# Will this change to a Trainium2 kernel pass its check?

The kernel runs 3 model parts in a row (vith, minicpm2, bitnet) on the 8 cores of one Trainium2 chip. It is written with Tile and Bass and kept as a source tree under src/, which a build step joins into one file. The check builds it, runs it in the instruction-level simulator with the race detector on, and compares the outputs with a reference. The source before the change passes.

## The change

~~~diff
--- a/src/bitnet/cache.py
+++ b/src/bitnet/cache.py
@@ -1,6 +1,6 @@
 from src.bitnet.config import E, PAIRS
 from src.common import transpose
-from src.common.group import BULK
+from src.common.group import MIDDLE
 from src.common.kit import ALU
 from src.common.weave_cost import pe
 def turn(k):
@@ -9,7 +9,7 @@
     k.kept["b.kT"] = kT
     for n, first in enumerate(range(0, PAIRS, 8)):
         count = min(8, PAIRS - first)
-        ps = transpose.blocks(k, BULK, [kn[:, p // 2, E * (p % 2) : E * (p % 2) + E] for p in range(first, first + count)])
+        ps = transpose.blocks(k, MIDDLE, [kn[:, p // 2, E * (p % 2) : E * (p % 2) + E] for p in range(first, first + count)])
         to = kT[:, 128 * first : 128 * (first + count)].rearrange("e (m p r) -> e m r p", p=128, r=2)
         transpose.copy(k, "act" if n % 2 else "dve", to, ps[:].rearrange("e (m r) p -> e m r p", r=2))
         yield pe(count, 128)
--- a/src/common/down.py
+++ b/src/common/down.py
@@ -15,8 +15,8 @@
             yield pe(c.tiles, 2 * c.e)
         x = k.traffic.piece([got[n]])
         x.scatter(got[n][:], part[:], "R (S u) (o f) -> S (o u) R f", o=8)
-        x.arrive(g.n == 1)
-    yield Wait(LANDED if g.n == 1 else BIG)
+        x.arrive(g.leads)
+    yield Wait(LANDED if g.leads else BIG)
 def sum_shares(k, c, g, x1):
     nc, got = k.nc, k.kept[f"{c.tag}.got{g.tag}"]
     y = k.kept[f"{c.tag}.y{g.tag}"] = k.sbuf(f"{c.tag}.y{g.tag}", [128, g.n, c.e])
@@ -26,7 +26,7 @@
             nc.tensor.matmul(ps[:], k.ident[:], got[t][:, r, :], start=r == 0, stop=r == 7)
         nc.vector.scalar_tensor_tensor(out=y[:, t, :], in0=ps[:], scalar=c.branch, in1=x1[:, t, :], op0=ALU.mult, op1=ALU.add)
         yield pe(8, c.e)
-def deliver(k, c, g, out):
+def deliver(k, c, g, n):
     whole = k.traffic.whole[c.tag]
     y, lo = k.kept[f"{c.tag}.y{g.tag}"], 128 * g.first
     rows = whole[lo : lo + g.tokens, :]
@@ -35,7 +35,7 @@
         owner.gather_rows(x, rows[128 * t : 128 * t + 128, :], y[:, t, :])
     x.arrive()
     for l in range(2):
-        to, from_ = owner.eighths(out[lo : lo + g.tokens, :], False), owner.eighths(rows, True)
+        to, from_ = owner.eighths(k.outs[n][lo : lo + g.tokens, :], False), owner.eighths(rows, True)
         k.nc.sync.dma_start(out=to[:, :, l, :], in_=from_[:, :, l, :])
     yield 0.0
 
--- a/src/common/exchange.py
+++ b/src/common/exchange.py
@@ -1,10 +1,10 @@
 from contextlib import contextmanager
 from src.common.weave_cost import LANDED
 CHIP = [list(range(8))]
-PIECES = 34
+PIECES = 38
 OWN_TIME = 1.7
 HELD_BACK = 9
-SLOTS = {"f": (7680, 6144), "b": (9216, 9216)}
+SLOTS = {"f": (7680, 6144), "m": (6144, 6144), "l": (3072, 3072)}
 HELD = {"x": 3072}
 WHOLE = {"v": (512, 1280), "m": (512, 1536)}
 _BYTES = {**{f"{c}{n}": size for c, sizes in SLOTS.items() for n, size in enumerate(sizes)}, **HELD}
--- a/src/common/group.py
+++ b/src/common/group.py
@@ -12,6 +12,9 @@
     def n(self):
         return len(self.tiles)
     @property
+    def leads(self):
+        return self.tag == "f"
+    @property
     def first(self):
         return self.tiles[0]
     @property
@@ -19,5 +22,7 @@
         return 128 * len(self.tiles)
 ALL = Group("a", (0, 1, 2, 3), (0, 1, 2, 3, 4, 5, 6, 7))
 FAST = Group("f", (0,), (0, 1, 2))
-BULK = Group("b", (1, 2, 3), (3, 4, 5, 6, 7))
+MIDDLE = Group("m", (1, 2), (3, 4, 5))
+LAST = Group("l", (3,), (6, 7))
+GROUPS = (FAST, MIDDLE, LAST)
 
--- a/src/common/owner.py
+++ b/src/common/owner.py
@@ -10,7 +10,7 @@
     k.kept[f"{c.tag}.mixg{g.tag}"] = mixg
     x = k.traffic.piece([mixg])
     x.scatter(mixg[:], mix[:], "R (S u) i f -> S (R u) i f")
-    x.arrive(g.n == 1)
+    x.arrive(g.leads)
 def turned_mix(k, c, g):
     mz, mixg = k.kept[f"{c.tag}.mz{g.tag}"], k.kept[f"{c.tag}.mixg{g.tag}"]
     for t in range(g.n):
@@ -39,7 +39,7 @@
     out = k.kept[key][:, 8 * t : 8 * t + 8, :]
     x = k.traffic.piece([out])
     x.gather(out, hT[:].rearrange("p f u -> p (f u)"), "R p c -> S p R c")
-    x.arrive(g.n == 1)
+    x.arrive(g.leads)
 def tokens(g, gathered, f):
     return gathered[:, :, 16 * f : 16 * f + 16]
 def gather_rows(x, out, rows):
--- a/src/minicpm2/attention.py
+++ b/src/minicpm2/attention.py
@@ -1,10 +1,12 @@
 from src.common import owner, softmax
+from src.common.group import GROUPS
 from src.common.kit import ACT
 from src.common.weave import Wait
 from src.common.weave_cost import OUT, pe
 from src.minicpm2.config import AUG, CFG, MINE, SCALE, WIDTH
 def run(k, g):
     nc, q, kk, v = k.nc, k.kept["m.q"], k.kept["m.k"], k.kept["m.v"]
+    yield from k.stream.need(*(f"m.kv{o.tag}" for o in GROUPS if o.first <= g.first))
     yield Wait(OUT)
     negmax = k.sbuf(f"m.negmax{g.tag}", [128, g.n, MINE])
     mix = k.sbuf(f"m.mix{g.tag}", [128, g.n, MINE * WIDTH])
--- a/src/minicpm2/mlp.py
+++ b/src/minicpm2/mlp.py
@@ -6,7 +6,7 @@
 def run(k, g):
     yield from k.stream.need("m.wg", "m.wu", "m.wdown")
     nc, h, ws = k.nc, k.kept[f"m.h2g{g.tag}"], (k.kept["m.wg"], k.kept["m.wu"])
-    yield Wait(LANDED if g.n == 1 else BIG)
+    yield Wait(LANDED if g.leads else BIG)
     hid = k.sbuf(f"m.hid{g.tag}", [128, MT, g.tokens])
     for m in range(MT):
         both = []
--- a/src/minicpm2/plan.py
+++ b/src/minicpm2/plan.py
@@ -1,7 +1,7 @@
-from src.common.group import BULK, FAST
+from src.common.group import GROUPS
 from src.minicpm2.config import COLS, D, KT, MINE, MT, WIDTH
 E = D // 8
-BOTH = lambda s: (f"{s}.f", f"{s}.b")
+ALL = lambda s: tuple(f"{s}.{g.tag}" for g in GROUPS)
 def _group(g):
     t, n = g.tag, g.n
     enter, qkv, att, mid, mlp = ((f"m.{s}.{t}",) for s in ("in", "qkv", "att", "mid", "mlp"))
@@ -11,7 +11,7 @@
         *[(f"m.{s}{j}{t}", n * b, qkv) for s, b in (("raw", 256), ("ra", 512), ("rb", 512)) for j in range(2)], (f"m.vT{t}", n * 256, qkv),
         (f"m.negmax{t}", n * MINE * 2, att), (f"m.rs{t}", MINE * 4, att), *[(f"m.p{j}{t}", 4 * MINE * 256, att) for j in range(2)],
         (f"m.mix{t}", n * COLS * 2, mlp), (f"m.mixg{t}", n * E * 2, mid), (f"m.mz{t}", n * KT * 96, mid),
-        (f"m.x1{t}", n * E * 4, ("b.norm",) if t == "f" else ("m.out.b",)),
+        (f"m.x1{t}", n * E * 4, ("b.norm",) if t == "f" else (f"m.out.{t}",)),
         (f"m.n2s{t}", 2 * n * 4, mid), (f"m.n2j{t}", E * 4, mid), (f"m.n2h{t}", n * E * 2, mid),
         *[(f"m.h2T{t}{i}", KT * 32, (f"out.m{t}",)) for i in range(n)],
         *[(f"m.silu{j}{t}", n * 512, mlp) for j in range(2)], (f"m.hid{t}", MT * n * 256, mlp),
@@ -19,11 +19,11 @@
         (f"m.y{t}", n * E * 2, ("end",)),
     ]
 REGIONS = [
-    *[(f"m.w{n}", KT * c * 2, BOTH("m.qkv")) for n, c in (("q", COLS), ("k", WIDTH), ("v", WIDTH))],
-    *[(f"m.{n}{s}", 4 * w * 2, ("turns",)) for n in ("cos", "sin") for s, w in (("", 32), ("4", 128))], ("m.turn", 2048, BOTH("m.qkv")),
-    ("m.q", 4 * MINE * 256, BOTH("m.att")), ("m.k", 1024, BOTH("m.att")), ("m.v", 4 * (WIDTH + 1) * 2, BOTH("m.att")),
-    ("m.wo", KT * D * 2, BOTH("m.mid")),
-    ("m.wg", KT * 960, BOTH("m.mlp")), ("m.wu", KT * 960, BOTH("m.mlp")), ("m.wdown", MT * D * 2, BOTH("m.mlp")),
-    *_group(FAST), *_group(BULK),
+    *[(f"m.w{n}", KT * c * 2, ALL("m.qkv")) for n, c in (("q", COLS), ("k", WIDTH), ("v", WIDTH))],
+    *[(f"m.{n}{s}", 4 * w * 2, ("turns",)) for n in ("cos", "sin") for s, w in (("", 32), ("4", 128))], ("m.turn", 2048, ALL("m.qkv")),
+    ("m.q", 4 * MINE * 256, ALL("m.att")), ("m.k", 1024, ALL("m.att")), ("m.v", 4 * (WIDTH + 1) * 2, ALL("m.att")),
+    ("m.wo", KT * D * 2, ALL("m.mid")),
+    ("m.wg", KT * 960, ALL("m.mlp")), ("m.wu", KT * 960, ALL("m.mlp")), ("m.wdown", MT * D * 2, ALL("m.mlp")),
+    *[r for g in GROUPS for r in _group(g)],
 ]
 
--- a/src/minicpm2/qkv.py
+++ b/src/minicpm2/qkv.py
@@ -27,7 +27,7 @@
 def run(k, g):
     nc, h = k.nc, k.kept[f"m.h1g{g.tag}"]
     yield from k.stream.need("m.wq", "m.wk", "m.wv", "m.turn")
-    yield Wait(LANDED if g.n == 1 else BIG)
+    yield Wait(LANDED if g.leads else BIG)
     wq, wk, wv = (k.kept[f"m.w{n}"] for n in "qkv")
     for t, parts in ((1, ((0, wq, 128), (64, wk, 0))), (0, ((0, wq, 0), (64, wq, 64)))):
         ps = k.bank(g, [128, g.tokens])
@@ -46,4 +46,5 @@
     yield pe(KT, g.tokens)
     pt = transpose.blocks(k, g, [vT[:WIDTH, 128 * i : 128 * i + 128] for i in range(g.n)], rows=WIDTH)
     transpose.copy(k, "dve", k.kept["m.v"][:, g.first : g.first + g.n, 0:WIDTH], pt[:])
+    k.kept[f"m.kv{g.tag}"] = True
 
--- a/src/minicpm2/rotation.py
+++ b/src/minicpm2/rotation.py
@@ -1,5 +1,5 @@
 from src.common import transpose
-from src.common.group import BULK
+from src.common.group import MIDDLE
 from src.common.kit import ALU
 def load(k):
     for name in ("cos", "sin"):
@@ -14,6 +14,6 @@
         nc.gpsimd.tensor_scalar(out=raw["sin"][:, :, j, :], in0=raw["sin"][:, :, j, :], scalar1=-1.0, scalar2=None, op0=ALU.mult)
     turn = k.kept["m.turn"] = k.sbuf("m.turn", [128, 2, 512])
     for n, name in enumerate(("cos", "sin")):
-        ps = transpose.blocks(k, BULK, [raw[name][:, i, :, :].rearrange("p j e -> p (j e)") for i in range(4)])
+        ps = transpose.blocks(k, MIDDLE, [raw[name][:, i, :, :].rearrange("p j e -> p (j e)") for i in range(4)])
         transpose.copy(k, "act", turn[:, n, :], ps[:].rearrange("p i t -> p (i t)"))
 
--- a/src/schedule.py
+++ b/src/schedule.py
@@ -1,3 +1,4 @@
+from functools import partial
 from src.bitnet import attention as b_attention
 from src.bitnet import cache as b_cache
 from src.bitnet import config as b_config
@@ -8,7 +9,7 @@
 from src.bitnet import qkv as b_qkv
 from src.bitnet import weights as b_weights
 from src.common import consts, down, exchange, owner, widen
-from src.common.group import BULK, FAST
+from src.common.group import FAST, GROUPS, LAST, MIDDLE
 from src.common.weave import weave
 from src.minicpm2 import attention as m_attention
 from src.minicpm2 import config as m_config
@@ -33,7 +34,7 @@
 OWN_BYTES = 2 * sum(n // 8 for _, n in OWN_ROWS)
 ALWAYS = [("c.ident", 256), ("c.ident32", 512), ("c.ones", 256), ("c.cols", 512), ("c.eps", 32), ("c.masks", 512), ("c.swap", 256),
           ("c.unit", 512), ("c.own", OWN_BYTES), ("c.widen", 10 * 256), ("c.packed", 4 * sum(n // 128 for _, n in PACKED))]
-LONG = ["b.turn", "m.turn", "m.q", "m.k", "m.v", "v.mzf", "v.mzb", "v.xresf", "v.xresb", "v.qk", "v.v"]
+LONG = ["b.turn", "m.turn", "m.q", "m.k", "m.v", *[f"v.{n}{g.tag}" for g in GROUPS for n in ("mz", "xres")], "v.qk", "v.v"]
 FIRST = [("c.cols16", 256), ("c.eighths", OWN_BYTES), ("c.spread", 256), ("c.packed16", 2 * sum(n // 128 for _, n in PACKED))]
 REGIONS = [*[(n, b, ("end",)) for n, b in ALWAYS], *[(n, b, ("prepare",)) for n, b in FIRST], *v_plan.REGIONS, *m_plan.REGIONS, *b_plan.REGIONS, *exchange.REGIONS]
 def _start(k):
@@ -47,7 +48,7 @@
     columns = consts.load_columns(k, "c.cols", COLUMNS, k.nc.gpsimd)
     m_rotation.load(k)
     k.packed.update(consts.packed_columns(k, "c.packed", PACKED, k.nc.gpsimd))
-    for g in (FAST, BULK):
+    for g in GROUPS:
         owner.blank_mix(k, v_config.CFG, g)
     m_qkv.prepare(k)
     k.kept["widen"] = widen.prepare(k, "c.widen", v_config.D, m_config.D)
@@ -57,37 +58,35 @@
     k.kept["prepare"] = own, columns
 def _prepare(k):
     own, columns = k.kept["prepare"]
-    k.own = consts.own_rows(k, BULK, OWN_ROWS, own)
+    k.own = consts.own_rows(k, MIDDLE, OWN_ROWS, own)
     v_weights.residual(k)
-    k.cols = consts.columns(k, "c.cols", BULK, *columns)
+    k.cols = consts.columns(k, "c.cols", MIDDLE, *columns)
     yield 0.5
 def _prepare_rotations(k):
     b_cache.rotation(k)
     m_rotation.prepare(k)
     yield 1.0
-F, B = (FAST,), (BULK,)
 LOG = False
 LEAD = [
-    ("v.att.f", v_attention.run, F), ("v.mid.f", v_mid.run, F), ("v.mlp.f", v_mlp.run, F),
-    ("m.in.f", m_enter.run, F), ("m.qkv.f", m_qkv.run, F), ("m.att.f", m_attention.run, F), ("m.mid.f", m_mid.run, F), ("m.mlp.f", m_mlp.run, F),
+    ("v.att.f", v_attention.run, (FAST,)), ("v.mid.f", v_mid.run, (FAST,)), ("v.mlp.f", v_mlp.run, (FAST,)),
+    ("m.in.f", m_enter.run, (FAST,)), ("m.qkv.f", m_qkv.run, (FAST,)), ("m.att.f", m_attention.run, (FAST,)),
+    ("m.mid.f", m_mid.run, (FAST,)), ("m.mlp.f", m_mlp.run, (FAST,)),
     ("b.norm", b_norm.run, ()), ("b.qkv", b_qkv.run, ()), ("b.attn", b_attention.run, ()), ("b.oproj", b_oproj.run, ()),
     ("b.up", b_mlp.up, ()), ("b.down", b_mlp.down, ()),
 ]
-FILL = [
-    ("prepare", _prepare, ()), ("v.att.b", v_attention.run, B), ("turns", _prepare_rotations, ()), ("v.mid.b", v_mid.run, B),
-    ("v.mlp.b", v_mlp.run, B), ("m.in.b", m_enter.run, B),
-    ("b.keys", b_cache.turn, ()), ("m.qkv.b", m_qkv.run, B), ("m.att.b", m_attention.run, B),
-    ("out.vf", down.deliver, None), ("out.vb", down.deliver, None),
-    ("m.mid.b", m_mid.run, B), ("m.mlp.b", m_mlp.run, B), ("m.out.b", m_mlp.out, B),
-    ("out.mf", down.deliver, None), ("out.mb", down.deliver, None),
-]
+def _fill(g, before, between):
+    t, a = g.tag, (g,)
+    return [
+        *before, (f"v.att.{t}", v_attention.run, a), (f"v.mid.{t}", v_mid.run, a), (f"v.mlp.{t}", v_mlp.run, a), (f"m.in.{t}", m_enter.run, a),
+        *between, (f"m.qkv.{t}", m_qkv.run, a), (f"m.att.{t}", m_attention.run, a), (f"m.mid.{t}", m_mid.run, a), (f"m.mlp.{t}", m_mlp.run, a),
+        (f"m.out.{t}", m_mlp.out, a), (f"out.m{t}", down.deliver, (m_config.CFG, g, 1)),
+    ]
+MIDDLE_CHAIN = _fill(MIDDLE, [("prepare", _prepare, ())], [("b.keys", b_cache.turn, ()), ("out.vf", down.deliver, (v_config.CFG, FAST, 0))])
+LAST_CHAIN = _fill(LAST, [("turns", _prepare_rotations, ())], [("out.vm", down.deliver, (v_config.CFG, MIDDLE, 0)), ("out.vl", down.deliver, (v_config.CFG, LAST, 0))])
+LAST_CHAIN.append(("out.mf", down.deliver, (m_config.CFG, FAST, 1)))
 LOADS = [*v_weights.LOADS, *m_weights.LOADS, *b_weights.LOADS]
-OUT = {"out.vf": (v_config.CFG, FAST, 0), "out.vb": (v_config.CFG, BULK, 0), "out.mf": (m_config.CFG, FAST, 1), "out.mb": (m_config.CFG, BULK, 1)}
-def _made(k, stage, function, args):
-    if args is None:
-        c, g, n = OUT[stage]
-        return stage, lambda: function(k, c, g, k.outs[n])
-    return stage, lambda: function(k, *args)
+def _chain(k, stages):
+    return [(stage, partial(function, k, *args)) for stage, function, args in stages]
 def run(k):
     log = []
     def over(stage):
@@ -96,7 +95,7 @@
     with k.tc.manual_schedule(), exchange.traffic(k):
         _start(k)
         over("start")
-        weave([[_made(k, *s) for s in LEAD], [_made(k, *s) for s in FILL]], over, k.stream.pump, v_start.SPAN, log)
+        weave([_chain(k, c) for c in (LEAD, MIDDLE_CHAIN, LAST_CHAIN)], over, k.stream.pump, v_start.SPAN, log)
     if LOG:
         print(log)
 
--- a/src/vith/mlp.py
+++ b/src/vith/mlp.py
@@ -6,7 +6,7 @@
 def run(k, g):
     yield from k.stream.need("v.wup", "v.wdown")
     nc, h, w = k.nc, k.kept[f"v.h2g{g.tag}"], k.kept["v.wup"]
-    yield Wait(LANDED if g.n == 1 else BIG)
+    yield Wait(LANDED if g.leads else BIG)
     hid = k.sbuf(f"v.hid{g.tag}", [128, MT, g.tokens])
     for m in range(MT):
         ps = k.bank(g, [128, g.tokens])
--- a/src/vith/plan.py
+++ b/src/vith/plan.py
@@ -1,7 +1,7 @@
-from src.common.group import BULK, FAST
+from src.common.group import GROUPS
 from src.vith.config import COLS, D, KT, MINE, MT, WIDTH
 E = D // 8
-BOTH = lambda s: (f"{s}.f", f"{s}.b")
+ALL = lambda s: tuple(f"{s}.{g.tag}" for g in GROUPS)
 def _group(g):
     t, n = g.tag, g.n
     att, mid, mlp = ((f"{s}.{t}",) for s in ("v.att", "v.mid", "v.mlp"))
@@ -22,8 +22,8 @@
     *[(f"v.hT{i}", 2 * D, ("start",)) for i in range(4)],
     *[(f"v.w{n}", KT * COLS * 2, ("start",)) for n in "qkv"], ("v.bv", COLS * 2, ("start",)), ("v.xres", 4 * E * 2, ("prepare",)),
     *[(f"v.tok{i}", 2 * COLS * 2, ("start",)) for i in range(2)],
-    ("v.qk", 4 * 1024, BOTH("v.att")), ("v.v", 4 * MINE * (WIDTH + 1) * 2, BOTH("v.att")),
-    ("v.wo", KT * D * 2, BOTH("v.mid")), ("v.wup", KT * MT * 256, BOTH("v.mlp")), ("v.wdown", MT * D * 2, BOTH("v.mlp")),
-    *_group(FAST), *_group(BULK),
+    ("v.qk", 4 * 1024, ALL("v.att")), ("v.v", 4 * MINE * (WIDTH + 1) * 2, ALL("v.att")),
+    ("v.wo", KT * D * 2, ALL("v.mid")), ("v.wup", KT * MT * 256, ALL("v.mlp")), ("v.wdown", MT * D * 2, ALL("v.mlp")),
+    *[r for g in GROUPS for r in _group(g)],
 ]
 
--- a/src/vith/weights.py
+++ b/src/vith/weights.py
@@ -1,5 +1,5 @@
 import concourse.bass as bass
-from src.common.group import BULK, FAST, place
+from src.common.group import GROUPS, place
 from src.common.kit import ALU, F32
 from src.common.stream import Load
 from src.vith.config import CFG
@@ -18,7 +18,7 @@
         nc.gpsimd.dma_start(out=raw[at : at + 16, :, :], in_=src)
 def residual(k):
     nc, e, raw = k.nc, CFG.e, k.kept["v.xres"]
-    for g in (FAST, BULK):
+    for g in GROUPS:
         t = k.kept[f"v.xres{g.tag}"] = k.sbuf(f"v.xres{g.tag}", [128, g.n, e], F32)
         bias = k.own["vith_b_o"].unsqueeze(1).to_broadcast([128, g.n, e])
         nc.gpsimd.tensor_tensor(out=t[:], in0=raw[:, g.first : g.first + g.n, :], in1=bias, op=ALU.add)
~~~

## Review

The change splits the group tagged b into MIDDLE and LAST. How does src/common/exchange.py hand out slots, pieces and semaphores?

~~~text
$ cat -n src/common/exchange.py | sed -n '1,80p'
1	from contextlib import contextmanager
2	from src.common.weave_cost import LANDED
3	CHIP = [list(range(8))]
4	PIECES = 34
5	OWN_TIME = 1.7
6	HELD_BACK = 9
7	SLOTS = {"f": (7680, 6144), "b": (9216, 9216)}
8	HELD = {"x": 3072}
9	WHOLE = {"v": (512, 1280), "m": (512, 1536)}
10	_BYTES = {**{f"{c}{n}": size for c, sizes in SLOTS.items() for n, size in enumerate(sizes)}, **HELD}
11	REGIONS = [(f"x.{name}", size, ("end",)) for name, size in _BYTES.items()]
12	class Traffic:
13	    def __init__(self, k):
14	        self.k, self.taken, self.open, self.turn = k, 0, [], dict.fromkeys(SLOTS, 1)
15	        self.slots = {name: k.sbuf(f"x.{name}", [128, size // 2]) for name, size in _BYTES.items()}
16	        self.whole = {name: k.nc.dram_tensor(f"{name}_whole", list(shape), k.bf16) for name, shape in WHOLE.items()}
17	        self.outs = [*(t[:] for t in self.slots.values()), *(t[:, :] for t in self.whole.values())]
18	    def receive(self, chain, shapes):
19	        self.turn[chain] = turn = 1 - self.turn[chain]
20	        views, at = [], 0
21	        for shape in shapes:
22	            n = 1
23	            for m in shape[1:]:
24	                n *= m
25	            view = self.slots[f"{chain}{turn}"][:, at : at + n]
26	            views.append(view if len(shape) == 2 else view.rearrange("p (a b) -> p a b", a=shape[1]))
27	            at += (n + 15) // 16 * 16
28	        return views
29	    def piece(self, outs):
30	        one = Piece(self.k, self.handle, *self.handle.sems[2 * self.taken : 2 * self.taken + 2], list(outs))
31	        self.taken += 1
32	        self.open.append(one)
33	        if len(self.open) > HELD_BACK:
34	            self.open.pop(0).settle()
35	        return one
36	    def give_back(self, regions):
37	        late = [one for one in self.open if any(one.reads(r) for r in regions)]
38	        for one in late:
39	            one.settle()
40	        self.open = [one for one in self.open if one not in late]
41	    def close(self):
42	        for one in self.open:
43	            one.settle()
44	class Piece:
45	    def __init__(self, k, handle, landed, sent, outs):
46	        self.k, self.handle, self.landed, self.sent, self.outs = k, handle, landed, sent, outs
47	        self.due, self.sources, self.each = 0, [], k.nc.gpsimd.remote_dma_broadcast_local_sem_inc
48	    def _send(self, out, in_, **word):
49	        self.due += self.handle.remote_dma_broadcast_einops(out, in_, remote_sem=self.landed, local_sem=self.sent, **word)
50	        self.sources.append(in_)
51	    def gather(self, out, in_, pattern, **sizes):
52	        self._send(out, in_, repeat=pattern, sizes=sizes or None)
53	    def scatter(self, out, in_, pattern, **sizes):
54	        self._send(out, in_, rearrange=pattern, sizes=sizes or None)
55	    def arrive(self, lead=False):
56	        self.handle.wait_inc(self.landed, self.due, acquire=self.outs)
57	        if lead:
58	            self.k.stream.hold(self.outs[0], LANDED)
59	        else:
60	            self.k.stream.busy(OWN_TIME * len(self.sources))
61	    def settle(self):
62	        self.handle.wait_inc(self.sent, len(self.sources) * self.each, acquire_for_writing=self.sources, block_collective=True)
63	    def reads(self, region):
64	        return any(s.tensor.name.startswith(region.replace(".", "_") + "_") for s in self.sources)
65	@contextmanager
66	def traffic(k):
67	    k.traffic = Traffic(k)
68	    with k.tc.collective(replica_groups=CHIP, shared_outs=k.traffic.outs, sems=2 * PIECES) as k.traffic.handle:
69	        yield
70	        k.traffic.close()
~~~

Each chain letter has two alternating slots, and there are 2 * PIECES semaphores (exchange.py lines 19 and 68). In the change LEAD, MIDDLE_CHAIN and LAST_CHAIN are run together by weave. How does src/common/weave.py choose the next chain and end stages?

~~~text
$ cat -n src/common/weave.py | sed -n '1,80p'
1	class Wait:
2	    def __init__(self, us):
3	        self.us = us
4	class _Chain:
5	    def __init__(self, stages, over, now):
6	        self.stages, self.over, self.ready, self.name, self.steps = list(stages), over, now, None, None
7	    @property
8	    def alive(self):
9	        return self.steps is not None or bool(self.stages)
10	    def step(self, now):
11	        if self.steps is None:
12	            self.name, make = self.stages.pop(0)
13	            self.steps = make()
14	        try:
15	            got = next(self.steps)
16	        except StopIteration:
17	            self.steps = None
18	            self.over(self.name)
19	            return now
20	        if isinstance(got, Wait):
21	            self.ready = now + got.us
22	            return now
23	        self.ready = now + got
24	        return self.ready
25	def weave(chains, over, tick, now, log=None):
26	    chains = [_Chain(c, over, now) for c in chains]
27	    while alive := [c for c in chains if c.alive]:
28	        ready = [c for c in alive if c.ready <= now]
29	        if not ready:
30	            now = min(c.ready for c in alive)
31	            continue
32	        tick(now)
33	        now = ready[0].step(now)
34	        if log is not None:
35	            log.append((round(now, 1), ready[0].name))
36	    return now
~~~

weave.py lines 28 to 33 step the first ready chain in list order. Hazards to follow: slot reuse, semaphore count, arena space, cross-chain kept keys, PSUM banks. What does need() in src/common/stream.py wait on?

~~~text
$ cat -n src/common/stream.py | sed -n '1,80p'
1	from src.common.weave import Wait
2	RING = 20
3	PART = 330_000
4	AHEAD = 4
5	SPARE = 27 * 1024
6	RATE = 250_000
7	EARLY = 4.0
8	class Load:
9	    def __init__(self, region, kind, *args, **more):
10	        self.region, self.kind, self.args, self.more = region, kind, args, more
11	class Stream:
12	    def __init__(self, k, loads):
13	        self.k, self.count, self.pending = k, 0, list(loads)
14	        self.ring = [k.tc.alloc_semaphore(f"load{n}") for n in range(RING)]
15	        self.clock, self.now, self.ready = 0.0, 0.0, {}
16	    def pump(self, now, until=None):
17	        self.now = now
18	        while self.clock <= (now + EARLY if until is None else until):
19	            if not self.pending or not self.k.arena.fits(self.pending[0].region, SPARE):
20	                return
21	            x = self.pending.pop(0)
22	            tile, parts = getattr(self, x.kind)(x.region, *x.args, **x.more)
23	            self.send(tile, parts)
24	            size = 0
25	            for out, _ in parts:
26	                size += 2 * out.shape[0] * out.shape[1] * out.shape[2]
27	            self.clock = max(self.clock, now) + size / RATE
28	            self.k.kept[x.region], self.ready[x.region] = tile, self.clock + 2.0
29	    def hold(self, buffer, us):
30	        self.clock = max(self.clock, self.now + us)
31	        sp = self.k.nc.sync
32	        sp.keepalive_nop([sp.lower_ap(buffer)])
33	    def busy(self, us):
34	        self.clock = max(self.clock, self.now) + us
35	    def need(self, *regions):
36	        while any(r not in self.k.kept for r in regions):
37	            yield Wait(0.5)
38	        late = max(self.ready.get(r, 0.0) for r in regions) - self.now
39	        if late > 0:
40	            yield Wait(late)
41	    def send(self, tile, parts):
42	        sp, first = self.k.nc.sync, self.count
43	        assert len(parts) <= RING - AHEAD
44	        self.count += len(parts)
45	        done = {(self.ring[n % RING], 16): [tile] for n in range(first, self.count)}
46	        with self.k.tc.tile_critical(name=f"load_{first}", done=done):
47	            for n, (out, in_) in enumerate(parts, first):
48	                m = n - AHEAD
49	                if m >= first:
50	                    sp.wait_ge(self.ring[m % RING], 16)
51	                elif m >= 0:
52	                    sp.wait_ge(self.ring[m % RING], 16 * (m // RING + 1))
53	                sp.dma_start(out=out, in_=in_).then_inc(self.ring[n % RING], 16)
54	    def by_core(self, region, name, rows, tiles):
55	        w = self.k.ins[name]
56	        t = self._tile(region, [rows, 8 * tiles, w.shape[1]])
57	        src = w[:, :].rearrange("(r p m) c -> p r m c", p=rows, m=tiles)
58	        return t, [(t[:rows, tiles * r : tiles * r + tiles, :], src[:, r, :, :]) for r in range(8)]
59	    def keys(self, region, name):
60	        rows = self.k.ins[name][:, :, :, :].rearrange("j h s e -> (j h s) e")
61	        return self._whole(region, rows.rearrange("(m p r) e -> p m (r e)", p=128, r=2))
62	    def values(self, region, name):
63	        return self._whole(region, self.k.ins[name][:, :, :, :].rearrange("j h s e -> s (j h) e"))
64	    def natural(self, region, name, rows=128):
65	        return self._whole(region, self.k.ins[name][:, :].rearrange("(t p) c -> p t c", p=rows))
66	    def packed(self, region, name):
67	        return self._whole(region, self.k.ins[name][:, :].rearrange("(p t) c -> p t c", p=128))
68	    def grouped(self, region, name):
69	        w = self.k.ins[name]
70	        d, n = w.shape
71	        nb = d // 256
72	        t, parts = self._tile(region, [128, 2 * nb, n]), []
73	        for l in range(2):
74	            src = w[d // 2 * l : d // 2 * (l + 1), :].rearrange("(p b) c -> p b c", b=nb)
75	            parts += self._by_tiles(t[:, nb * l : nb * l + nb, :], src)
76	        return t, parts
77	    def _whole(self, region, src):
78	        t = self._tile(region, list(src.shape))
79	        return t, self._by_tiles(t[: src.shape[0]], src)
80	    def _tile(self, region, shape):
~~~

need() polls k.kept for the key and waits on a load time (stream.py lines 35 to 40), so the new m.kv keys are met once qkv.py sets them. Where are over, reserve, fits, sbuf and the psum bank defined?

~~~text
$ grep -rnE 'def (over|reserve|fits|sbuf|bank|place|take|receive|blocks|give|copy|settle)|arena|\.bank\(|receive\(|k\.psum|tile_pool|\.piece\(' src
src/main.py:2:from src.common.arena import Arena, Banks
src/main.py:9:    with tc.sbuf_pool(name="arena", bufs=1) as sbuf, tc.psum_pool(name="banks", bufs=1) as psum:
src/minicpm2/mlp.py:14:            ps = k.bank(g, [128, g.tokens])
src/minicpm2/attention.py:14:            ps = k.bank(g, [128, 512])
src/minicpm2/attention.py:25:            ps = k.bank(g, [128, MINE, 128])
src/minicpm2/attention.py:32:        ps = k.bank(g, [128, MINE, WIDTH + 1])
src/minicpm2/qkv.py:17:    swapped = k.bank(g, [128, g.tokens])
src/minicpm2/qkv.py:33:        ps = k.bank(g, [128, g.tokens])
src/minicpm2/qkv.py:41:    ps = k.bank(g, [128, g.tokens])
src/schedule.py:93:    def over(stage):
src/schedule.py:94:        k.arena.over(stage, k.traffic.give_back)
src/schedule.py:95:    k.arena.reserve([n for n, *_ in (*exchange.REGIONS, *ALWAYS)] + LONG)
src/common/down.py:6:    got = k.kept[f"{c.tag}.got{g.tag}"] = k.traffic.receive(g.tag, [[128, 8, c.e]] * g.n)
src/common/down.py:10:            ps = k.bank(g, [128, 2, c.e])
src/common/down.py:16:        x = k.traffic.piece([got[n]])
src/common/down.py:24:        ps = k.bank(g, [128, c.e])
src/common/down.py:33:    x = k.traffic.piece([rows])
src/common/transpose.py:2:def blocks(k, g, parts, rows=128):
src/common/transpose.py:3:    ps = k.bank(g, [128, len(parts), rows], BF16)
src/common/transpose.py:8:def copy(k, engine, out, in_):
src/common/owner.py:9:    [mixg] = k.traffic.receive(g.tag, [[128, g.n, c.e]])
src/common/owner.py:11:    x = k.traffic.piece([mixg])
src/common/owner.py:23:        ps = k.bank(g, [128, c.e])
src/common/owner.py:36:        [k.kept[key]] = k.traffic.receive(g.tag, [[128, g.n * 8, c.kt * 16]])
src/common/owner.py:40:    x = k.traffic.piece([out])
src/common/kit.py:6:    def __init__(self, tc, ins, outs, arena, banks):
src/common/kit.py:8:        self.arena, self.banks = arena, banks
src/common/kit.py:11:    def sbuf(self, region, shape, dtype=BF16):
src/common/kit.py:12:        return self.arena.tile(region, shape, dtype)
src/common/kit.py:13:    def bank(self, g, shape, dtype=F32):
src/common/arena.py:20:    def fits(self, region, spare):
src/common/arena.py:24:    def reserve(self, regions):
src/common/arena.py:37:    def over(self, stage, before):
src/common/stream.py:19:            if not self.pending or not self.k.arena.fits(self.pending[0].region, SPARE):
src/common/stream.py:81:        return self.k.arena.tile(region, shape, self.k.bf16, top=True)
src/common/widen.py:32:    ps = k.bank(g, [128, out.shape[-1]])
src/common/consts.py:52:    ps = k.bank(g, [128, 128], BF16)
src/common/consts.py:71:        ps = k.bank(g, [128, n])
src/common/exchange.py:18:    def receive(self, chain, shapes):
src/common/exchange.py:36:    def give_back(self, regions):
(78 lines in all)
~~~

The definitions are in src/common/arena.py lines 20 to 37 and src/common/kit.py lines 11 to 13. How are regions placed and freed?

~~~text
$ cat -n src/common/arena.py | sed -n '1,80p'
1	from concourse import mybir
2	USABLE = 206 * 1024
3	BANK = 2048
4	class Arena:
5	    def __init__(self, pool, regions):
6	        self.pool, self.count, self.peak = pool, 0, 0
7	        self.live = {}
8	        self.size = {name: (size + 31) // 32 * 32 for name, size, _ in regions}
9	        self.open = {name: {*last} for name, _, last in regions}
10	        assert len(self.size) == len(regions), "a region is listed twice"
11	    def _place(self, size, top):
12	        taken = sorted(self.live.values())
13	        gaps, at = [], 0
14	        for o, n in [*taken, (USABLE, 0)]:
15	            if o - at >= size:
16	                gaps.append((at, o))
17	            at = max(at, o + n)
18	        assert gaps, f"no room for {size} bytes in {sorted((o, n, r) for r, (o, n) in self.live.items())}"
19	        return gaps[-1][1] - size if top else gaps[0][0]
20	    def fits(self, region, spare):
21	        free = USABLE - sum(n for _, n in self.live.values())
22	        taken = [0, *(o + n for o, n in sorted(self.live.values()))], [*(o for o, _ in sorted(self.live.values())), USABLE]
23	        return free >= self.size[region] + spare and max(b - a for a, b in zip(*taken)) >= self.size[region]
24	    def reserve(self, regions):
25	        for r in regions:
26	            self.live[r] = (self._place(self.size[r], False), self.size[r])
27	    def tile(self, region, shape, dtype, top=False):
28	        need = 2 if dtype == mybir.dt.bfloat16 else 4
29	        for n in shape[1:]:
30	            need *= n
31	        assert need <= self.size[region], f"{region}: {need} bytes in {self.size[region]}"
32	        if region not in self.live:
33	            self.live[region] = (self._place(self.size[region], top), self.size[region])
34	            self.peak = max(self.peak, sum(n for _, n in self.live.values()))
35	        self.count += 1
36	        return self.pool.tile([128, *shape[1:]], dtype, name=f"{region.replace('.', '_')}_{self.count}", offset=self.live[region][0])
37	    def over(self, stage, before):
38	        mine = [r for r in self.live if stage in self.open[r]]
39	        for region in mine:
40	            self.open[region].discard(stage)
41	        free = [r for r in mine if not self.open[r]]
42	        before(free)
43	        for region in free:
44	            del self.live[region]
45	class Banks:
46	    def __init__(self, pool):
47	        self.pool, self.count = pool, 0
48	    def tile(self, bank, shape, dtype):
49	        self.count += 1
50	        return self.pool.tile(shape, dtype, name=f"bank{bank}_{self.count}", offset=bank * BANK)
~~~

What does src/common/down.py do for receiving, sharing, summing and delivering per group?

~~~text
$ cat -n src/common/down.py | sed -n '1,45p'
1	from src.common import owner, transpose
2	from src.common.kit import ALU
3	from src.common.weave import Wait
4	from src.common.weave_cost import BIG, LANDED, pe
5	def scatter_shares(k, c, g, hid, w):
6	    got = k.kept[f"{c.tag}.got{g.tag}"] = k.traffic.receive(g.tag, [[128, 8, c.e]] * g.n)
7	    for n, i in enumerate(g.tiles):
8	        part = k.sbuf(f"{c.tag}.part{i}", [128, c.d])
9	        for j in range(4):
10	            ps = k.bank(g, [128, 2, c.e])
11	            for m in range(c.tiles):
12	                columns = w[: c.rows, m, :].rearrange("p (l j c) -> p j l c", l=2, j=4)[:, j]
13	                k.nc.tensor.matmul(ps[:], hid[: c.rows, m, 128 * n : 128 * n + 128], columns, start=m == 0, stop=m == c.tiles - 1)
14	            transpose.copy(k, "act" if j % 2 else "dve", part[:, 2 * c.e * j : 2 * c.e * (j + 1)], ps[:].rearrange("p l c -> p (l c)"))
15	            yield pe(c.tiles, 2 * c.e)
16	        x = k.traffic.piece([got[n]])
17	        x.scatter(got[n][:], part[:], "R (S u) (o f) -> S (o u) R f", o=8)
18	        x.arrive(g.n == 1)
19	    yield Wait(LANDED if g.n == 1 else BIG)
20	def sum_shares(k, c, g, x1):
21	    nc, got = k.nc, k.kept[f"{c.tag}.got{g.tag}"]
22	    y = k.kept[f"{c.tag}.y{g.tag}"] = k.sbuf(f"{c.tag}.y{g.tag}", [128, g.n, c.e])
23	    for t in range(g.n):
24	        ps = k.bank(g, [128, c.e])
25	        for r in range(8):
26	            nc.tensor.matmul(ps[:], k.ident[:], got[t][:, r, :], start=r == 0, stop=r == 7)
27	        nc.vector.scalar_tensor_tensor(out=y[:, t, :], in0=ps[:], scalar=c.branch, in1=x1[:, t, :], op0=ALU.mult, op1=ALU.add)
28	        yield pe(8, c.e)
29	def deliver(k, c, g, out):
30	    whole = k.traffic.whole[c.tag]
31	    y, lo = k.kept[f"{c.tag}.y{g.tag}"], 128 * g.first
32	    rows = whole[lo : lo + g.tokens, :]
33	    x = k.traffic.piece([rows])
34	    for t in range(g.n):
35	        owner.gather_rows(x, rows[128 * t : 128 * t + 128, :], y[:, t, :])
36	    x.arrive()
37	    for l in range(2):
38	        to, from_ = owner.eighths(out[lo : lo + g.tokens, :], False), owner.eighths(rows, True)
39	        k.nc.sync.dma_start(out=to[:, :, l, :], in_=from_[:, :, l, :])
40	    yield 0.0
~~~

What does src/common/owner.py receive per group?

~~~text
$ cat -n src/common/owner.py | sed -n '1,70p'
1	from src.common.kit import ALU, F32
2	from src.common.weave_cost import pe
3	def blank_mix(k, c, g):
4	    t = k.kept[f"{c.tag}.mz{g.tag}"] = k.sbuf(f"{c.tag}.mz{g.tag}", [128, c.kt, g.n, 48])
5	    k.nc.gpsimd.memset(t[:], 0.0)
6	def turn(k, c, out, rows):
7	    k.nc.vector.transpose(out=out.rearrange("p (l b) u -> p b l u", l=2), in_=rows.rearrange("p (e b) -> p b e", b=c.nb))
8	def send_mix(k, c, g, mix):
9	    [mixg] = k.traffic.receive(g.tag, [[128, g.n, c.e]])
10	    k.kept[f"{c.tag}.mixg{g.tag}"] = mixg
11	    x = k.traffic.piece([mixg])
12	    x.scatter(mixg[:], mix[:], "R (S u) i f -> S (R u) i f")
13	    x.arrive(g.n == 1)
14	def turned_mix(k, c, g):
15	    mz, mixg = k.kept[f"{c.tag}.mz{g.tag}"], k.kept[f"{c.tag}.mixg{g.tag}"]
16	    for t in range(g.n):
17	        turn(k, c, mz[:, :, t, 16:32], mixg[:, t, :])
18	    return mz
19	def output_product(k, c, g, mz, w, residual, sums=None):
20	    nc = k.nc
21	    x1 = k.kept[f"{c.tag}.x1{g.tag}"] = k.sbuf(f"{c.tag}.x1{g.tag}", [128, g.n, c.e], F32)
22	    for t in range(g.n):
23	        ps = k.bank(g, [128, c.e])
24	        for f in range(c.kt):
25	            for half in range(2):
26	                for j in range(4):
27	                    at = c.e * (4 * half + j)
28	                    first, last = f == half == 0, f == c.kt - 1 and half == 1
29	                    nc.tensor.matmul(ps[32 * j : 32 * j + 32, :], mz[:, f, t, 16 - 16 * half : 48 - 16 * half], w[:, f, at : at + c.e], start=first, stop=last)
30	        kw = {} if sums is None else {"accum_out": sums[:, t : t + 1]}
31	        nc.vector.scalar_tensor_tensor(out=x1[:, t, :], in0=ps[:], scalar=c.branch, in1=residual[:, t, :], op0=ALU.mult, op1=ALU.add, **kw)
32	        yield pe(8 * c.kt, 40)
33	def gather_turned(k, c, g, name, t, h):
34	    key = f"{c.tag}.{name}g{g.tag}"
35	    if t == 0:
36	        [k.kept[key]] = k.traffic.receive(g.tag, [[128, g.n * 8, c.kt * 16]])
37	    hT = k.sbuf(f"{c.tag}.{name}T{g.tag}{t}", [128, c.kt, 16])
38	    turn(k, c, hT[:], h)
39	    out = k.kept[key][:, 8 * t : 8 * t + 8, :]
40	    x = k.traffic.piece([out])
41	    x.gather(out, hT[:].rearrange("p f u -> p (f u)"), "R p c -> S p R c")
42	    x.arrive(g.n == 1)
43	def tokens(g, gathered, f):
44	    return gathered[:, :, 16 * f : 16 * f + 16]
45	def gather_rows(x, out, rows):
46	    x.gather(out, rows, "R (o u) f -> S (R u) (o f)", o=8)
47	def eighths(rows, in_place_order):
48	    return rows.rearrange("t (j l c) -> t j l c" if in_place_order else "t (l j c) -> t j l c", j=4, l=2)
~~~

Region names carry tags and free on their last stage (arena.py 38 to 44), slots alternate, and LAST gets two PSUM banks. Hazards: three live banks in LAST, arena room, piece count, missing cross-chain keys. Line 50 of arena.py only places a bank; how does src/common/kit.py pick one per group?

~~~text
$ cat -n src/common/kit.py | sed -n '1,40p'
1	from concourse import mybir
2	BF16, F32 = mybir.dt.bfloat16, mybir.dt.float32
3	ACT, ALU, AXIS = mybir.ActivationFunctionType, mybir.AluOpType, mybir.AxisListType
4	class Kit:
5	    bf16 = BF16
6	    def __init__(self, tc, ins, outs, arena, banks):
7	        self.tc, self.nc, self.ins, self.outs = tc, tc.nc, ins, outs
8	        self.arena, self.banks = arena, banks
9	        self.kept = {}
10	        self.turn = {}
11	    def sbuf(self, region, shape, dtype=BF16):
12	        return self.arena.tile(region, shape, dtype)
13	    def bank(self, g, shape, dtype=F32):
14	        at = self.turn[g.tag] = (self.turn.get(g.tag, -1) + 1) % len(g.banks)
15	        return self.banks.tile(g.banks[at], shape, dtype)
~~~

kit.py line 14 cycles through g.banks, so LAST reuses a bank after two draws and MIDDLE after three. Do lines of src/minicpm2/qkv.py hold more than two banks live across one step?

~~~text
$ cat -n src/minicpm2/qkv.py | sed -n '1,60p'
1	from src.common import owner, transpose
2	from src.common.kit import ALU, F32
3	from src.common.weave import Wait
4	from src.common.weave_cost import LANDED, BIG, OUT, pe
5	from src.minicpm2.config import AUG, KT, MINE, WIDTH
6	def prepare(k):
7	    nc = k.nc
8	    q, kk = k.sbuf("m.q", [128, 4, MINE, 128]), k.sbuf("m.k", [128, 512])
9	    nc.gpsimd.memset(kk[AUG : AUG + 1, :], 1.0)
10	    v = k.sbuf("m.v", [128, 4, WIDTH + 1])
11	    nc.gpsimd.memset(v[:, :, WIDTH : WIDTH + 1], 1.0)
12	    k.kept.update({"m.q": q, "m.k": kk, "m.v": v})
13	def _rotated(k, g, t, ps):
14	    nc, cols = k.nc, slice(128 * g.first, 128 * g.first + g.tokens)
15	    raw = k.sbuf(f"m.raw{t}{g.tag}", [128, g.tokens])
16	    nc.scalar.copy(out=raw[:], in_=ps[:])
17	    swapped = k.bank(g, [128, g.tokens])
18	    nc.tensor.matmul(swapped[:], k.swap[:], raw[:], start=True, stop=True)
19	    a, b = (k.sbuf(f"m.r{c}{t}{g.tag}", [128, g.tokens], F32) for c in "ab")
20	    nc.vector.tensor_tensor(out=a[:], in0=raw[:], in1=k.kept["m.turn"][:, 0, cols], op=ALU.mult)
21	    nc.vector.tensor_tensor(out=b[:], in0=swapped[:], in1=k.kept["m.turn"][:, 1, cols], op=ALU.mult)
22	    for j in range(2):
23	        head, rows = 2 * t + j, slice(64 * j, 64 * j + 64)
24	        to = k.kept["m.k"][:WIDTH, cols] if head == MINE else k.kept["m.q"][:WIDTH, g.first : g.first + g.n, head, :]
25	        two = [x[rows, :] if head == MINE else x[rows, :].rearrange("p (i t) -> p i t", t=128) for x in (a, b)]
26	        nc.vector.tensor_tensor(out=to, in0=two[0], in1=two[1], op=ALU.add)
27	def run(k, g):
28	    nc, h = k.nc, k.kept[f"m.h1g{g.tag}"]
29	    yield from k.stream.need("m.wq", "m.wk", "m.wv", "m.turn")
30	    yield Wait(LANDED if g.n == 1 else BIG)
31	    wq, wk, wv = (k.kept[f"m.w{n}"] for n in "qkv")
32	    for t, parts in ((1, ((0, wq, 128), (64, wk, 0))), (0, ((0, wq, 0), (64, wq, 64)))):
33	        ps = k.bank(g, [128, g.tokens])
34	        for f in range(KT):
35	            for row, w, c in parts:
36	                nc.tensor.matmul(ps[row : row + 64, :], w[:, f, c : c + 64], owner.tokens(g, h, f), start=f == 0, stop=f == KT - 1)
37	            if f == 5:
38	                yield pe(6, g.tokens)
39	        yield pe(6, g.tokens)
40	        _rotated(k, g, t, ps)
41	    ps = k.bank(g, [128, g.tokens])
42	    for f in range(KT):
43	        nc.tensor.matmul(ps[:WIDTH, :], wv[:, f, :], owner.tokens(g, h, f), start=f == 0, stop=f == KT - 1)
44	    vT = k.sbuf(f"m.vT{g.tag}", [128, g.tokens])
45	    nc.scalar.copy(out=vT[:WIDTH, :], in_=ps[:WIDTH, :])
46	    yield pe(KT, g.tokens)
47	    pt = transpose.blocks(k, g, [vT[:WIDTH, 128 * i : 128 * i + 128] for i in range(g.n)], rows=WIDTH)
48	    transpose.copy(k, "dve", k.kept["m.v"][:, g.first : g.first + g.n, 0:WIDTH], pt[:])
~~~

qkv.py draws ps at line 33 and swapped at line 17, after the last read of ps at line 16, and LAST has two banks. rotation.py line 17 of the change draws two MIDDLE banks from the LAST chain. Which keys, banks and tiles does src/minicpm2/attention.py use per group, and do its keys reach past those that the new need() covers?

~~~text
$ cat -n src/minicpm2/attention.py | sed -n '1,60p'
1	from src.common import owner, softmax
2	from src.common.kit import ACT
3	from src.common.weave import Wait
4	from src.common.weave_cost import OUT, pe
5	from src.minicpm2.config import AUG, CFG, MINE, SCALE, WIDTH
6	def run(k, g):
7	    nc, q, kk, v = k.nc, k.kept["m.q"], k.kept["m.k"], k.kept["m.v"]
8	    yield Wait(OUT)
9	    negmax = k.sbuf(f"m.negmax{g.tag}", [128, g.n, MINE])
10	    mix = k.sbuf(f"m.mix{g.tag}", [128, g.n, MINE * WIDTH])
11	    for t, i in enumerate(g.tiles):
12	        n = 128 * i + 128
13	        for h in range(MINE):
14	            ps = k.bank(g, [128, 512])
15	            nc.tensor.matmul(ps[:, :n], q[:WIDTH, i, h, :], kk[:WIDTH, :n], start=True, stop=False)
16	            nc.tensor.matmul(ps[:, 128 * i : n], k.ident[:], k.masks[:, 0, :], start=False, stop=True)
17	            softmax.negated_max(k, negmax[:, t, h : h + 1], ps[:, :n])
18	            yield pe(2, n // 2 + 64)
19	        yield Wait(OUT if g.n == 1 else 0.3)
20	        softmax.max_row(k, g, AUG, q[AUG : AUG + 1, i, :, :], negmax[:, t, :])
21	    yield Wait(OUT)
22	    for t, i in enumerate(g.tiles):
23	        p = k.sbuf(f"m.p{t % 2}{g.tag}", [128, 4, MINE, 128])
24	        for j in range(i + 1):
25	            ps = k.bank(g, [128, MINE, 128])
26	            nc.tensor.matmul(ps[:], kk[: AUG + 1, 128 * j : 128 * j + 128], q[: AUG + 1, i, :, :], start=True, stop=i != j)
27	            if i == j:
28	                nc.tensor.matmul(ps[:], k.ident[:], k.masks[:, 1:2, :].to_broadcast([128, MINE, 128]), start=False, stop=True)
29	            nc.scalar.activation(out=p[:, j, :, :], in_=ps[:], func=ACT.Exp, scale=SCALE)
30	            yield pe(1 + (i == j), 384)
31	        yield Wait(OUT if g.n == 1 else 0.6)
32	        ps = k.bank(g, [128, MINE, WIDTH + 1])
33	        for h in range(MINE):
34	            for j in range(i + 1):
35	                nc.tensor.matmul(ps[:, h, :], p[:, j, h, :], v[:, j, :], start=j == 0, stop=j == i)
36	        softmax.normalized(k, f"m.rs{g.tag}", mix[:, t, :].rearrange("p (h e) -> p h e", h=MINE), ps, MINE, WIDTH)
37	        yield pe(MINE * (i + 1), WIDTH)
38	    owner.send_mix(k, CFG, g, mix)
~~~

Attention reads keys to tile i at most. How many banks does src/minicpm2/mlp.py hold live at once, and what do out and run read?

~~~text
$ cat -n src/minicpm2/mlp.py | sed -n '1,50p'
1	from src.common import down, owner
2	from src.common.kit import ACT, ALU, F32
3	from src.common.weave import Wait
4	from src.common.weave_cost import BIG, LANDED, pe
5	from src.minicpm2.config import CFG, KT, MT, ROWS
6	def run(k, g):
7	    yield from k.stream.need("m.wg", "m.wu", "m.wdown")
8	    nc, h, ws = k.nc, k.kept[f"m.h2g{g.tag}"], (k.kept["m.wg"], k.kept["m.wu"])
9	    yield Wait(LANDED if g.n == 1 else BIG)
10	    hid = k.sbuf(f"m.hid{g.tag}", [128, MT, g.tokens])
11	    for m in range(MT):
12	        both = []
13	        for w in ws:
14	            ps = k.bank(g, [128, g.tokens])
15	            for f in range(KT):
16	                nc.tensor.matmul(ps[:ROWS, :], w[:, f, ROWS * m : ROWS * m + ROWS], owner.tokens(g, h, f), start=f == 0, stop=f == KT - 1)
17	                if g.n > 1 and f == 5:
18	                    yield pe(6, g.tokens)
19	            both.append(ps)
20	            yield pe(12 if g.n == 1 else 6, g.tokens)
21	        s = k.sbuf(f"m.silu{m % 2}{g.tag}", [128, g.tokens], F32)
22	        nc.scalar.activation(out=s[:ROWS, :], in_=both[0][:ROWS, :], func=ACT.Silu)
23	        nc.vector.tensor_tensor(out=hid[:ROWS, m, :], in0=s[:ROWS, :], in1=both[1][:ROWS, :], op=ALU.mult)
24	    yield from down.scatter_shares(k, CFG, g, hid, k.kept["m.wdown"])
25	def out(k, g):
26	    yield from down.sum_shares(k, CFG, g, k.kept[f"m.x1{g.tag}"])
~~~

In mlp.py two banks stay live at lines 13 to 23 and LAST has two, both read before the next draw. What do the lines of src/bitnet/cache.py need and draw in turn and rotation, now run from different chains?

~~~text
$ cat -n src/bitnet/cache.py | sed -n '1,50p'
1	from src.bitnet.config import E, PAIRS
2	from src.common import transpose
3	from src.common.group import BULK
4	from src.common.kit import ALU
5	from src.common.weave_cost import pe
6	def turn(k):
7	    yield from k.stream.need("b.kn")
8	    kn, kT = k.kept["b.kn"], k.arena.tile("b.kT", [128, PAIRS * 128], k.bf16, top=True)
9	    k.kept["b.kT"] = kT
10	    for n, first in enumerate(range(0, PAIRS, 8)):
11	        count = min(8, PAIRS - first)
12	        ps = transpose.blocks(k, BULK, [kn[:, p // 2, E * (p % 2) : E * (p % 2) + E] for p in range(first, first + count)])
13	        to = kT[:, 128 * first : 128 * (first + count)].rearrange("e (m p r) -> e m r p", p=128, r=2)
14	        transpose.copy(k, "act" if n % 2 else "dve", to, ps[:].rearrange("e (m r) p -> e m r p", r=2))
15	        yield pe(count, 128)
16	def rotation(k):
17	    nc = k.nc
18	    turn = k.kept["b.turn"] = k.sbuf("b.turn", [128, 128])
19	    cos, sin = k.cols["bitnet_cos"], k.cols["bitnet_sin"]
20	    nc.vector.tensor_scalar(out=turn[:], in0=k.ident[:], scalar1=cos, scalar2=None, op0=ALU.mult)
21	    nc.vector.tensor_scalar(out=turn[0:64, 64:128], in0=k.ident[0:64, 0:64], scalar1=sin[0:64, :], scalar2=None, op0=ALU.mult)
22	    nc.vector.tensor_scalar(out=turn[64:128, 0:64], in0=k.ident[64:128, 64:128], scalar1=sin[64:128, :], scalar2=-1.0, op0=ALU.mult, op1=ALU.mult)
~~~

src/bitnet/cache.py needs b.kn and draws one bank per yield. Arena room was not worked through to a full sum and stays open. Does the changed kernel pass the check?

## Verdict

1. The change splits tiles 1, 2, 3 into MIDDLE and LAST with own banks, slots and chains.
2. Slots: owner.py 9 and 36 and down.py 6 need at most 3072 bytes a tile in minicpm2; the new sizes are 6144 for two tiles and 3072 for one. Each chain still alternates two slots. A remote overwrite follows a gather or scatter that depends on the old read.
3. Banks: kit.py 14 cycles inside a group. LAST has two; mlp.py 13 to 23 holds two, qkv.py reads ps for the last time at 16 before it draws swapped at 17, and attention consumes each before the next draw. Turns draws MIDDLE banks from LAST, at a Wait of MIDDLE, likely with none open.
4. Keys: attention.py reads tiles up to i. The new need() waits on m.kv of those groups, set after m.v is written.
5. Order: weave.py 28 to 33 favours earlier chains, so prepare precedes turns, and MIDDLE likely makes v.ym before out.vm.
6. Pieces: two mix and two delivery pieces a group make four more for the added group; PIECES grows from 34 to 38. That is 76 semaphores, with 20 for the ring.
7. The heaviest risk is arena room: b.kT takes PAIRS * 256 bytes from the 27 * 1024 spare while LAST also allocates. No full sum was made, so this stays open. Weights listed under ALL(...) hold until their stage is over in every group and streamed loads wait through fits(), so the room likely suffices.

Forecast: passes.

## The check

~~~text
tile_stack_vith_minicpm2_bitnet.py: 43 modules, 1479 lines
Relative error of output 0 in the simulator: 3.726e-03
Relative error of output 1 in the simulator: 4.159e-03
Relative error of output 2 in the simulator: 7.263e-03
1 passed
~~~

## What the pass rests on

The check answered that the changed kernel passes, with three relative errors below 8e-03. The added need() in src/minicpm2/attention.py is the new link from MIDDLE to LAST over m.k and m.v. Does the kernel still pass when that line is gone?

The need() on m.kv keys holds a group's attention until m.qkv of every group up to it has been traced. LAST reads m.k and m.v for tiles 0 to 3, while MIDDLE may still stand at b.keys, whose need on b.kn comes before its m.qkv. Without the line LAST can likely trace its attention before MIDDLE writes columns 128 to 383 of m.k, so no dependency exists from those later writes to these reads. The score matmul should then read unwritten SBUF, reported as uninitialized.

~~~diff
--- a/src/minicpm2/attention.py
+++ b/src/minicpm2/attention.py
@@ -6,7 +6,6 @@
 from src.minicpm2.config import AUG, CFG, MINE, SCALE, WIDTH
 def run(k, g):
     nc, q, kk, v = k.nc, k.kept["m.q"], k.kept["m.k"], k.kept["m.v"]
-    yield from k.stream.need(*(f"m.kv{o.tag}" for o in GROUPS if o.first <= g.first))
     yield Wait(OUT)
     negmax = k.sbuf(f"m.negmax{g.tag}", [128, g.n, MINE])
     mix = k.sbuf(f"m.mix{g.tag}", [128, g.n, MINE * WIDTH])
~~~

Bad read: the score matmul of m.att.l at line 15 or so of src/minicpm2/attention.py likely reads columns of m.k that MIDDLE has not written, and should be named uninitialized.

~~~text
tile_stack_vith_minicpm2_bitnet.py: 43 modules, 1478 lines
E   concourse.bass_interp.WorkerFailure: Worker process crashed during simulation: 1 (exit code 1), 3 (exit code 1), 4 (exit code 1), 5 (exit code 1), 6 (exit code 1), 7 (exit code 1), 8 (exit code 1)
E   Worker 1 raised RuntimeError: Attempt to read data for sbuf tensor m_k_37_380 (id: 42) accessed memory that's partially uninitialized [len(self.mem_ids) = 263]
E   caused by RuntimeError: in instruction I-2579: OpDebugInfo(OpDebugInfoData { op_name: None, tensorizer_id: None, filename: Some("tile_stack_vith_minicpm2_bitnet.py"), lineno: Some(942), bass_funcname: Some("minicpm2_attention__run"), kernel_name: Some("test_tile_stack_vith_minicpm2_bitnet:timed_kernel"), 
E   (The other workers' errors are in this exception's `raised`, and on stderr.)
1 failed
~~~

## Why

The change puts MIDDLE and LAST in separate chains, so LAST's attention in src/minicpm2/attention.py reads columns of m.k and m.v that another chain's m.qkv writes. The added need() polls for the m.kv keys, which the changed src/minicpm2/qkv.py sets after those writes are traced. With that line the check passed; with it alone removed, worker 1 raised in minicpm2_attention__run on partially uninitialized m_k. The message names neither the group nor the columns, so LAST overtaking MIDDLE is the likely path, not an isolated one; slots, banks, PIECES and arena room were not tried separately.

For tile 3's attention, m.qkv of tiles 1 and 2 came first by stage order in the source before the change and by need() in the version that passed; the split with neither failed.

Read before the verdict: src/common/exchange.py:1-80, src/common/weave.py:1-80, src/common/stream.py:1-80, src/common/arena.py:1-80, src/common/down.py:1-45, src/common/owner.py:1-70, src/common/kit.py:1-40, src/minicpm2/qkv.py:1-60, src/minicpm2/attention.py:1-60, src/minicpm2/mlp.py:1-50, src/bitnet/cache.py:1-50.
